# Will this change to a Trainium2 kernel pass its check?

The kernel runs 3 model parts in a row (retnet, t5enc, opt) on the 8 cores of one Trainium2 chip. It is written with Tile and Bass and kept as a source tree under src/, which a build step joins into one file. The check builds it, runs it in the instruction-level simulator with the race detector on, and compares the outputs with a reference. The source before the change passes.

## The change

~~~diff
--- a/src/retnet/layer.py
+++ b/src/retnet/layer.py
@@ -17,6 +17,7 @@
         env.stream.start()
         env.vectors.turn()
         self.angle_rows, self.angles, self.fade, self.res, self.turned = angle_rows, None, None, {}, {}
+        self.scaled = {}
         self.keys, self.values = [], []
     def place(self, c):
         return Place(c, c.index, c.index)
@@ -38,6 +39,7 @@
             start.append(tables.start_fade(env) if not start else None)
         extras = [lambda: residual_of(first), fade, lambda: residual_of(second), fade, lambda: env.consts.more(env)]
         yield from self.turn(second, BETWEEN, extras)
+        self.scaled_angles(second)
         for _ in env.vectors.groups[1:]:
             env.vectors.turn()
             yield BETWEEN
@@ -54,15 +56,20 @@
             if extras:
                 extras.pop(0)()
             yield wait
-        self.angles = self.angles or tables.angles(env, self.angle_rows)
-        cos, sin = tables.scaled_angles(env, self.angles[c], stats.along_rows(env, scale, c), c)
-        self.turned[c] = h, scale, cos, sin
+        self.turned[c] = h, scale
+    def scaled_angles(self, c):
+        if c not in self.scaled:
+            env = self.env
+            self.angles = self.angles or tables.angles(env, self.angle_rows)
+            along = stats.along_rows(env, self.turned[c][1], c)
+            self.scaled[c] = tables.scaled_angles(env, self.angles[c], along, c)
+        return self.scaled[c]
     def line(self, c, hand_over):
         env, place = self.env, self.place(c)
         yield lambda: len(self.keys) == c.index and c in self.turned
-        h, scale, cos, sin = self.turned[c]
+        h, scale = self.turned[c]
         env.before_send(56)
-        q, k, val, gate = yield from qkvg.run(env, h, scale, cos, sin, c)
+        q, k, val, gate = yield from qkvg.run(env, h, scale, lambda: self.scaled_angles(c), c)
         self.keys.append(k)
         self.values.append(val)
         env.before_send(12)
--- a/src/retnet/qkvg.py
+++ b/src/retnet/qkvg.py
@@ -3,7 +3,7 @@
 from src.common.linear import accumulate, tiles_by_token
 from src.common.weights import Rows
 from src.retnet import config
-def turned(env, name, area, h, cos, sin, chunk):
+def turned(env, name, area, h, angles, chunk):
     nc, n = env.nc, chunk.size
     yield from env.stream.wait([name])
     weight = env.stream.get(name)
@@ -13,6 +13,7 @@
         pairs = [(weight[:, k, first : config.DK : 2], h[:, k, :]) for k in range(KT)]
         accumulate(env, banks[-1][:, 0:n], pairs)
     even, odd = banks
+    cos, sin = angles()
     out = env.tile(f"{area}_{chunk.index}", [P, 2, n], BF)
     for i, (a, b, op) in enumerate(((even, odd, ALU.subtract), (odd, even, ALU.add))):
         left, right = env.tile("ret_turn", [P, n], F32), env.tile("ret_turn", [P, n], F32)
@@ -33,9 +34,9 @@
     yield from tiles_by_token(env, "lin", tokens, weight, config.DV, chunk.blocks, evacuate)
     env.stream.done(*weight.names)
     return out
-def run(env, h, scale, cos, sin, chunk):
-    q = yield from turned(env, "ret.q.0", "ret_q", h, cos, sin, chunk)
-    k = yield from turned(env, "ret.k.0", "ret_k", h, cos, sin, chunk)
+def run(env, h, scale, angles, chunk):
+    q = yield from turned(env, "ret.q.0", "ret_q", h, angles, chunk)
+    k = yield from turned(env, "ret.k.0", "ret_k", h, angles, chunk)
     val = yield from by_token(env, "ret.v", "ret_val", h, scale, ACT.Copy, chunk)
     gate = yield from by_token(env, "ret.g", "ret_gate", h, scale, ACT.Silu, chunk)
     return q, k, val, gate
--- a/src/retnet/tables.py
+++ b/src/retnet/tables.py
@@ -15,7 +15,7 @@
     out = {c: [] for c in config.CHUNKS}
     for rows in loaded:
         for c in config.CHUNKS:
-            turned = transpose_blocks(env, "wide", [rows[:, b.start // P, :] for b in c.blocks])
+            turned = transpose_blocks(env, "t5_turn", [rows[:, b.start // P, :] for b in c.blocks])
             tile = env.tile(f"ret_angles_{c.index}", [P, c.size], BF)
             copy(env, tile[:].rearrange("p (b q) -> p b q", q=P), turned)
             out[c].append(tile)
~~~

## Review

The diff moves transpose_blocks in src/retnet/tables.py from the tile name "wide" to "t5_turn" and, for the first chunk, calls the angle scaling later, after the banks of turned are filled. Where are the names t5_turn, wide and transpose_blocks used or placed in src?

~~~text
$ grep -rnE 't5_turn|"wide"|transpose_blocks' src
src/retnet/inputs.py:7:from src.common.transpose import transpose_blocks
src/retnet/inputs.py:24:            turned = transpose_blocks(env, "wide", [rows[:, q * P : (q + 1) * P] for q in range(k, k + HALF)])
src/retnet/inputs.py:41:        turned = transpose_blocks(env, "wide", [rows[:, j * P : (j + 1) * P] for j in range(J)])
src/retnet/tables.py:4:from src.common.transpose import transpose_blocks
src/retnet/tables.py:18:            turned = transpose_blocks(env, "wide", [rows[:, b.start // P, :] for b in c.blocks])
src/retnet/retention.py:6:from src.common.transpose import transpose_blocks
src/retnet/retention.py:43:        turned = transpose_blocks(env, "wide", [gated[:, e * P : (e + 1) * P] for e in range(config.KV_TILES)])
src/retnet/qkvg.py:12:        banks.append(env.bank("wide"))
src/common/transpose.py:3:def transpose_blocks(env, area, blocks):
src/common/output.py:6:from src.common.transpose import transpose_blocks
src/common/output.py:79:        turned = transpose_blocks(env, "wide", [mine[:, j, b.here] for j in range(J)])
src/common/project.py:22:            banks = [env.bank("wide") for _ in range(AT_ONCE)]
src/common/project.py:36:    bank = env.bank("wide")
src/common/attention.py:7:from src.common.transpose import transpose_blocks
src/common/attention.py:38:        copy(env, turned[tile][:, half, 0:sees, b.here], transpose_blocks(env, plan.banks, blocks))
src/layout.py:63:    "wide": (2, 1, 4),
src/layout.py:67:    "t5_turn": (6, 1, 2),
src/t5enc/plan.py:5:BEFORE_OPT = [("t5_bias", 2816, 4), *_line(0), *_line(1), ("t5_exp", 1536, 3), ("t5_turned", 9216, 1)]
~~~

The grep shows "wide" at src/layout.py:63 and "t5_turn" at line 67, and qkvg.py:12 takes banks of "wide". What do the tuples in src/layout.py mean, and which banks does "t5_turn" share with other names?

~~~text
$ cat -n src/layout.py | sed -n '1,80p'
1	from src.common.arena import stack
2	from src.opt import plan as opt
3	from src.opt.config import EPS as OPT_EPS
4	from src.retnet import plan as retnet
5	from src.retnet.config import EPS as RET_EPS, EPS_HEAD as RET_EPS_HEAD
6	from src.t5enc import plan as t5enc
7	from src.t5enc.config import EPS as T5_EPS
8	LIMIT = 212_800
9	EPSILONS = sorted({RET_EPS, RET_EPS_HEAD, T5_EPS, OPT_EPS})
10	_COMMON = [
11	    ("zeros", 256, 1),
12	    ("ones", 256, 1),
13	    ("ones32", 512, 1),
14	    ("ident", 256, 1),
15	    ("ident32", 512, 1),
16	    ("flip", 256, 1),
17	    ("flip32", 512, 1),
18	    ("vector_rows", 256, 2),
19	    ("vectors_0", 64, 1),
20	    ("vectors_1", 256, 1),
21	    ("vectors_2", 256, 1),
22	    ("exact_0", 32, 1),
23	    ("exact_1", 128, 1),
24	    ("exact_2", 128, 1),
25	    ("eps", 32, 2),
26	    ("dev_rows_0", 768, 1),
27	    ("dev_rows_2", 768, 1),
28	    ("stat_rows_0", 1536, 1),
29	    ("stat_rows_1", 1536, 1),
30	    ("stat_rows_2", 1536, 1),
31	    ("stat_row", 1536, 2),
32	    ("square_0", 1536, 1),
33	    ("square_1", 1536, 1),
34	    ("column_0", 32, 1),
35	    ("column_1", 32, 1),
36	    ("top", 32, 16),
37	    ("diag", 512, 1),
38	    ("scale_0", 1536, 1),
39	    ("scale_1", 1536, 1),
40	    *((f"send_{c}_{j}", 384 if c == 2 else 768, 1) for c in range(3) for j in range(2)),
41	    ("rows_out_0", 1536, 1),
42	    ("rows_out_1", 1536, 1),
43	    ("out_0", 1536, 1),
44	    ("out_1", 1536, 1),
45	    ("res_0", 3072, 1),
46	    ("res_1", 3072, 1),
47	    ("h_0", 12416, 1),
48	    ("met_0", 12288, 1),
49	]
50	_PARTS = [("part_0", 6144, 1), ("part_1", 6144, 1)]
51	SBUF, _at = stack(0, *_COMMON)
52	_parts, _end = stack(_at, *_PARTS)
53	_early, _early_end = stack(_at, *retnet.EARLY)
54	assert _early_end <= _end
55	_layers = [stack(_end, *areas) for areas in (retnet.AREAS, t5enc.AREAS, opt.AREAS)]
56	assert _layers[2][1] <= stack(_end, *t5enc.BEFORE_OPT)[1]
57	_second, LOW = stack(max(end for _, end in _layers), ("h_1", 12416, 1), ("met_1", 12288, 1))
58	for _areas in (_parts, _early, _second, *(areas for areas, _ in _layers)):
59	    SBUF |= _areas
60	LOW_LATE = _layers[2][1]
61	BANKS = {
62	    "lin": (0, 1, 2),
63	    "wide": (2, 1, 4),
64	    "ret_scores": (2, 1, 2),
65	    "ret_mix": (4, 1, 2),
66	    "t5_scores": (2, 2, 2),
67	    "t5_turn": (6, 1, 2),
68	    "opt_scores": (2, 1, 3),
69	    "opt_turn": (5, 1, 2),
70	    "small": (7, 1, 1),
71	}
72	def add_loads(stream, ins, t5_done):
73	    loads = opt.loads(ins)
74	    stream.add(retnet.loads(ins) + t5enc.loads(ins) + loads[: opt.EARLY], LOW)
75	    for load in loads[opt.EARLY :]:
76	        load.when = t5_done
77	    stream.add(loads[opt.EARLY :], LOW_LATE)
78	def vectors(ins):
79	    (first, second), (third, last) = retnet.vectors(ins), opt.vectors(ins)
80	    return [first, second + t5enc.vectors(ins) + third, last]
~~~

The grep shows the definition of transpose_blocks at src/common/transpose.py:3. How does it take its bank, with which type and shape, and how does it fill it?

~~~text
$ cat -n src/common/transpose.py | sed -n '1,30p'
1	from src.common.dims import P
2	from src.common.env import BF
3	def transpose_blocks(env, area, blocks):
4	    n, (p, f) = len(blocks), blocks[0].shape
5	    bank = env.bank(area, [P, 1024], BF)
6	    out = bank[0:f, 0 : n * p].rearrange("f (n p) -> f n p", p=p)
7	    for i, block in enumerate(blocks):
8	        env.transpose(out[:, i, :], block, env.consts.ident[0:p, 0:p])
9	    return out
~~~

The grep shows the only changed line of src/retnet/tables.py at line 18. What do angles and scaled_angles allocate and write, and on which engines?

~~~text
$ cat -n src/retnet/tables.py | sed -n '1,60p'
1	from src.common.dims import P
2	from src.common.env import ACT, ALU, BF, F32
3	from src.common.evac import copy
4	from src.common.transpose import transpose_blocks
5	from src.retnet import config
6	from concourse import mybir
7	BLOCKS = config.TOKENS // P
8	def load_angles(env):
9	    out = []
10	    for name in ("retnet_cos", "retnet_sin"):
11	        out.append(env.tile("trig_rows", [P, BLOCKS, P], BF))
12	        env.nc.sync.dma_start(out=out[-1][:], in_=env.ins[name].rearrange("(b p) f -> p b f", p=P))
13	    return out
14	def angles(env, loaded):
15	    out = {c: [] for c in config.CHUNKS}
16	    for rows in loaded:
17	        for c in config.CHUNKS:
18	            turned = transpose_blocks(env, "wide", [rows[:, b.start // P, :] for b in c.blocks])
19	            tile = env.tile(f"ret_angles_{c.index}", [P, c.size], BF)
20	            copy(env, tile[:].rearrange("p (b q) -> p b q", q=P), turned)
21	            out[c].append(tile)
22	    return out
23	def scaled_angles(env, tables, along, chunk):
24	    out = []
25	    for name, table in zip(("ret_cos", "ret_sin"), tables):
26	        tile = env.tile(f"{name}_{chunk.index}", [P, chunk.size], F32)
27	        env.nc.vector.tensor_tensor(tile[:], table[:], along, ALU.mult)
28	        out.append(tile)
29	    return out
30	def start_fade(env):
31	    nc = env.nc
32	    decay = env.tile("ret_bn", [P, 1], BF)
33	    nc.gpsimd.dma_start(out=decay[:], in_=env.ins["retnet_log_decay"][0:1].partition_broadcast(P))
34	    decay32 = env.tile("ret_bn", [P, 1], F32)
35	    nc.vector.tensor_copy(decay32[:], decay[:])
36	    gap = env.tile("fade_gap", [P, config.TOKENS], mybir.dt.int32)
37	    nc.gpsimd.iota(gap[:], pattern=[[1, config.TOKENS]], base=0, channel_multiplier=-1)
38	    out = env.tile("ret_fade", [P, config.TOKENS], F32)
39	    nc.vector.tensor_scalar(out[:], gap[:], 0.0, None, ALU.max)
40	    env.exp_table()
41	    nc.scalar.activation(out[:], out[:], ACT.Exp, scale=decay32[:])
42	    return out
43	def finish_fade(env, out):
44	    nc = env.nc
45	    nc.vector.tensor_scalar(out[:], out[:], config.KEY_SCALE, None, ALU.mult)
46	    nc.gpsimd.affine_select(
47	        out[:], out[:], pattern=[[1, config.TOKENS]], compare_op=ALU.is_ge, fill=0.0, base=0, channel_multiplier=-1
48	    )
49	    return out
~~~

Line 67 of src/layout.py gives "t5_turn" (6, 1, 2), line 70 gives "small" (7, 1, 1), and line 5 of src/common/transpose.py takes one bank per call. How do env.bank and BANKS read the tuple, and who takes "small"?

~~~text
$ grep -rnE 'BANKS|def bank|def tile\(|"small"|banks=|def stack|ret_angles|ret_turn|ret_cos|ret_sin|trig_rows|ret_fade|along_rows' src
src/main.py:33:        env = Env(tc, ctx, ins, outs, layout.SBUF, layout.BANKS)
src/retnet/layer.py:58:        cos, sin = tables.scaled_angles(env, self.angles[c], stats.along_rows(env, scale, c), c)
src/retnet/tables.py:11:        out.append(env.tile("trig_rows", [P, BLOCKS, P], BF))
src/retnet/tables.py:19:            tile = env.tile(f"ret_angles_{c.index}", [P, c.size], BF)
src/retnet/tables.py:25:    for name, table in zip(("ret_cos", "ret_sin"), tables):
src/retnet/tables.py:38:    out = env.tile("ret_fade", [P, config.TOKENS], F32)
src/retnet/mlp.py:15:        bank, pre = env.bank("lin"), env.tile("ret_turn", [P, n], F32)
src/retnet/plan.py:7:            [(f"ret_angles_{c}", 768, 2), (f"ret_cos_{c}", 1536, 1), (f"ret_sin_{c}", 1536, 1)],
src/retnet/plan.py:8:            [(f"ret_faded_{c}", blocks * 768, 1)],
src/retnet/plan.py:20:    Shared(_line(1, 6), [("trig_rows", 1536, 2)]),
src/retnet/plan.py:21:    ("ret_fade", 3072, 1),
src/retnet/plan.py:24:    Shared([("ret_turn", 1536, 3)], [("x_junk", 4096, 1)], [("fade_gap", 3072, 1)]),
src/retnet/retention.py:11:    out = env.tile(f"ret_faded_{chunk.index}", [P, last, chunk.size], BF)
src/retnet/qkvg.py:18:        left, right = env.tile("ret_turn", [P, n], F32), env.tile("ret_turn", [P, n], F32)
src/common/stats.py:5:def along_rows(env, column, chunk):
src/common/stats.py:6:    c, bank = env.consts, env.bank("small")
src/common/stats.py:14:    bank, row = env.bank("small"), env.tile("stat_row", [1, 1, chunk.size], F32)
src/common/stats.py:19:    bank = env.bank("small")
src/common/stats.py:47:            bank = env.bank("small")
src/common/arena.py:6:    def tile(self, shape, dtype, name):
src/common/arena.py:20:    def tile(self, area, shape, dtype, name=None):
src/common/arena.py:22:    def bank(self, area, shape=(P, 512), dtype=mybir.dt.float32, name=None):
src/common/arena.py:27:def stack(base, *rows):
src/common/vectors.py:17:        turned = env.bank("small", [P, 1024], BF)
src/common/env.py:22:    def tile(self, area, shape, dtype=BF, name=None):
src/common/env.py:24:    def bank(self, area, shape=(128, 512), dtype=F32, name=None):
src/layout.py:61:BANKS = {
src/layout.py:70:    "small": (7, 1, 1),
src/opt/norm.py:49:        bank = self.env.bank("small")
~~~

The grep for the bank names showed qkvg.py:12 taking "wide" banks before the moved call. In which order does turned in src/retnet/qkvg.py take banks, yield and read the angles, on the old source?

~~~text
$ cat -n src/retnet/qkvg.py | sed -n '1,45p'
1	from src.common.dims import KT, P
2	from src.common.env import ACT, ALU, BF, F32
3	from src.common.linear import accumulate, tiles_by_token
4	from src.common.weights import Rows
5	from src.retnet import config
6	def turned(env, name, area, h, cos, sin, chunk):
7	    nc, n = env.nc, chunk.size
8	    yield from env.stream.wait([name])
9	    weight = env.stream.get(name)
10	    banks = []
11	    for first in (0, 1):
12	        banks.append(env.bank("wide"))
13	        pairs = [(weight[:, k, first : config.DK : 2], h[:, k, :]) for k in range(KT)]
14	        accumulate(env, banks[-1][:, 0:n], pairs)
15	    even, odd = banks
16	    out = env.tile(f"{area}_{chunk.index}", [P, 2, n], BF)
17	    for i, (a, b, op) in enumerate(((even, odd, ALU.subtract), (odd, even, ALU.add))):
18	        left, right = env.tile("ret_turn", [P, n], F32), env.tile("ret_turn", [P, n], F32)
19	        nc.vector.tensor_tensor(left[:], a[:, 0:n], cos[:], ALU.mult)
20	        nc.vector.tensor_tensor(right[:], b[:, 0:n], sin[:], ALU.mult)
21	        nc.vector.tensor_tensor(out[:, i, :], left[:], right[:], op)
22	    env.stream.done(name)
23	    yield 0
24	    return out
25	def by_token(env, name, area, h, scale, func, chunk):
26	    weight = Rows(env.stream, name, KT, 8)
27	    out = env.tile(f"{area}_{chunk.index}", [P, len(chunk.blocks), config.DV], BF)
28	    def evacuate(i, block, bank):
29	        if func != ACT.Copy:
30	            env.other_table()
31	        env.nc.scalar.activation(out[:, i, :], bank, func, scale=scale[:, i : i + 1])
32	    tokens = lambda block: [h[:, k, block.here] for k in range(KT)]
33	    yield from tiles_by_token(env, "lin", tokens, weight, config.DV, chunk.blocks, evacuate)
34	    env.stream.done(*weight.names)
35	    return out
36	def run(env, h, scale, cos, sin, chunk):
37	    q = yield from turned(env, "ret.q.0", "ret_q", h, cos, sin, chunk)
38	    k = yield from turned(env, "ret.k.0", "ret_k", h, cos, sin, chunk)
39	    val = yield from by_token(env, "ret.v", "ret_val", h, scale, ACT.Copy, chunk)
40	    gate = yield from by_token(env, "ret.g", "ret_gate", h, scale, ACT.Silu, chunk)
41	    return q, k, val, gate
~~~

The diff moves the making of the angles inside src/retnet/layer.py from turn to a later method. Which yields, orders and chunks surround turn and line in the source before the change?

~~~text
$ cat -n src/retnet/layer.py | sed -n '1,80p'
1	from src.common import output, project, residual, stats
2	from src.common.dims import J, P
3	from src.common.env import BF
4	from src.common.exchange import Place
5	from src.retnet import config, inputs, mlp, qkvg, retention, tables
6	BETWEEN = 4000
7	class Layer:
8	    def __init__(self, env):
9	        self.env = env
10	        first, second = config.CHUNKS
11	        env.vectors.load(env.nc.sync)
12	        self.rows = {first: inputs.load_blocks(env, first)}
13	        env.stream.start(2)
14	        angle_rows = tables.load_angles(env)
15	        env.stream.start(2)
16	        self.rows[second] = inputs.load_blocks(env, second)
17	        env.stream.start()
18	        env.vectors.turn()
19	        self.angle_rows, self.angles, self.fade, self.res, self.turned = angle_rows, None, None, {}, {}
20	        self.keys, self.values = [], []
21	    def place(self, c):
22	        return Place(c, c.index, c.index)
23	    def inputs(self):
24	        env = self.env
25	        env.before_send(0)
26	        first, second = config.CHUNKS
27	        yield from self.turn(first, 0, ())
28	        core = env.nc.gpsimd.partition_id()
29	        own = {c: inputs.load_own(env, c, core) for c in config.CHUNKS}
30	        for _ in env.vectors.groups[1:]:
31	            env.vectors.load(env.nc.gpsimd)
32	        yield 2 * BETWEEN
33	        def residual_of(c):
34	            self.res[c] = inputs.own_features(env, c, own[c])
35	        def fade(start=[]):
36	            if start:
37	                self.fade = tables.finish_fade(env, start[0])
38	            start.append(tables.start_fade(env) if not start else None)
39	        extras = [lambda: residual_of(first), fade, lambda: residual_of(second), fade, lambda: env.consts.more(env)]
40	        yield from self.turn(second, BETWEEN, extras)
41	        for _ in env.vectors.groups[1:]:
42	            env.vectors.turn()
43	            yield BETWEEN
44	    def turn(self, c, between, extras):
45	        env, extras = self.env, list(extras)
46	        h = env.exchange.feature_view(self.place(c))
47	        steps = inputs.turn(env, h, c, self.rows[c], between)
48	        while True:
49	            try:
50	                wait = next(steps)
51	            except StopIteration as end:
52	                scale = end.value
53	                break
54	            if extras:
55	                extras.pop(0)()
56	            yield wait
57	        self.angles = self.angles or tables.angles(env, self.angle_rows)
58	        cos, sin = tables.scaled_angles(env, self.angles[c], stats.along_rows(env, scale, c), c)
59	        self.turned[c] = h, scale, cos, sin
60	    def line(self, c, hand_over):
61	        env, place = self.env, self.place(c)
62	        yield lambda: len(self.keys) == c.index and c in self.turned
63	        h, scale, cos, sin = self.turned[c]
64	        env.before_send(56)
65	        q, k, val, gate = yield from qkvg.run(env, h, scale, cos, sin, c)
66	        self.keys.append(k)
67	        self.values.append(val)
68	        env.before_send(12)
69	        yield lambda: self.fade is not None and c in self.res
70	        mix = yield from retention.run(env, q, self.keys, self.values, gate, self.fade, c)
71	        res = self.res[c]
72	        arrivals = yield from project.partial(env, "ret.o", mix, 2, place, c)
73	        scale = yield from residual.add_and_send(env, place, arrivals, res, res, "ret.g_m", config.EPS, c)
74	        env.before_send(19)
75	        arrivals = yield from mlp.run(env, h, scale, place, c)
76	        out = env.tile(f"out_{c.index}", [P, J, c.size], BF)
77	        yield from residual.add(env, place, arrivals, res, out)
78	        hand_over(out)
79	        yield 20_000
80	        yield from output.deliver(env, out, c, 0, 20_000)
~~~

With the diff, angles() can run after the first banks of turned, and its trig_rows tiles can then stay live longer; src/retnet/plan.py:20 shares them with _line(1, 6). Hazards: trig_rows overwritten, bank 7 shared with "small" (PSUM), SBUF areas, and waits across engines. Which names lie in that shared area?

~~~text
$ cat -n src/retnet/plan.py | sed -n '1,60p'
1	from src.common.arena import Shared
2	from src.common.dims import KT
3	from src.common.weights import by_rows, rows
4	def _line(c, blocks):
5	    return [
6	        Shared(
7	            [(f"ret_angles_{c}", 768, 2), (f"ret_cos_{c}", 1536, 1), (f"ret_sin_{c}", 1536, 1)],
8	            [(f"ret_faded_{c}", blocks * 768, 1)],
9	            [(f"ret_mixT_{c}", 3072, 1)],
10	        ),
11	        (f"ret_q_{c}", 1536, 1),
12	        (f"ret_k_{c}", 1536, 1),
13	        (f"ret_val_{c}", 3072, 1),
14	        (f"ret_gate_{c}", 3072, 1),
15	        Shared([(f"ret_mix_{c}", 2048, 3)], [(f"ret_hid_{c}", 3072, 1)], [(f"ret_own_{c}", 1536, 1)]),
16	        (f"ret_cols_{c}", 32, 4),
17	    ]
18	AREAS = [
19	    *_line(0, 3),
20	    Shared(_line(1, 6), [("trig_rows", 1536, 2)]),
21	    ("ret_fade", 3072, 1),
22	    ("ret_gated", 1024, 2),
23	    ("ret_bn", 32, 4),
24	    Shared([("ret_turn", 1536, 3)], [("x_junk", 4096, 1)], [("fade_gap", 3072, 1)]),
25	]
26	EARLY = [("x_rows", 4096, 3)]
27	def loads(ins):
28	    w = {k.removeprefix("retnet_w_"): v for k, v in ins.items() if k.startswith("retnet_w_")}
29	    return (
30	        by_rows("ret.q", w["q"], KT)
31	        + by_rows("ret.k", w["k"], KT)
32	        + by_rows("ret.v", w["v"], 8)
33	        + by_rows("ret.g", w["g"], 8)
34	        + by_rows("ret.o", w["o"], 2)
35	        + by_rows("ret.up", w["up"], 8)
36	        + by_rows("ret.down", w["down"], 2)
37	    )
38	def vectors(ins):
39	    return [(["ret.g_a"], rows(ins["retnet_g_a"]))], [(["ret.g_m"], rows(ins["retnet_g_m"]))]
~~~

The grep shows the tile, bank and stack functions in src/common/arena.py. Does the arena order two names that overlap in bytes or banks, such as "t5_turn" and "small" at bank 7, or only two tiles of one name?

~~~text
$ cat -n src/common/arena.py | sed -n '1,60p'
1	from concourse import mybir
2	from src.common.dims import BANK, P
3	class Area:
4	    def __init__(self, pool, base, slot, count):
5	        self.pool, self.base, self.slot, self.count, self.turn = pool, base, slot, count, 0
6	    def tile(self, shape, dtype, name):
7	        size = mybir.dt.size(dtype)
8	        for n in shape[1:]:
9	            size *= n
10	        assert size <= self.slot, (name, size, self.slot)
11	        at = self.base + self.turn % self.count * self.slot
12	        self.turn += 1
13	        return self.pool.tile(list(shape), dtype, name=name, offset=at)
14	class Arena:
15	    def __init__(self, tc, ctx, sbuf, banks):
16	        self.pool = pool = ctx.enter_context(tc.sbuf_pool(name="arena", bufs=1))
17	        psum = ctx.enter_context(tc.psum_pool(name="banks", bufs=1))
18	        self.sbuf = {k: Area(pool, *v) for k, v in sbuf.items()}
19	        self.banks = {k: Area(psum, first * BANK, width * BANK, n) for k, (first, width, n) in banks.items()}
20	    def tile(self, area, shape, dtype, name=None):
21	        return self.sbuf[area].tile(shape, dtype, name or area)
22	    def bank(self, area, shape=(P, 512), dtype=mybir.dt.float32, name=None):
23	        return self.banks[area].tile(shape, dtype, name or area)
24	class Shared:
25	    def __init__(self, *lists):
26	        self.lists = lists
27	def stack(base, *rows):
28	    out = {}
29	    for row in rows:
30	        if isinstance(row, Shared):
31	            stacks = [stack(base, *rows) for rows in row.lists]
32	            for areas, _ in stacks:
33	                out |= areas
34	            base = max(end for _, end in stacks)
35	            continue
36	        name, slot, count = row
37	        assert slot % 32 == 0, name
38	        out[name] = (base, slot, count)
39	        base += slot * count
40	    return out, base
~~~

Line 6 of src/common/stats.py takes the "small" bank in along_rows, which for the first chunk now runs after the first projection. What does along_rows return, what does it read, and how long does its bank stay in use?

~~~text
$ cat -n src/common/stats.py | sed -n '1,60p'
1	from src.common.dims import CORES, D, J, P
2	from src.common.env import ALU, BF, F32
3	from src.common.linear import accumulate
4	from src.common.roots import inverse_root
5	def along_rows(env, column, chunk):
6	    c, bank = env.consts, env.bank("small")
7	    for i, b in enumerate(chunk.blocks):
8	        diag = env.tile("diag", [P, P], F32)
9	        env.nc.vector.tensor_scalar(diag[:], c.ident32[:], column[:, i : i + 1], None, ALU.mult)
10	        env.matmul(bank[:, b.here], c.ones32[:], diag[:])
11	    return bank[:, 0 : chunk.size]
12	def sum_rows(env, tiles, chunk):
13	    env.exchange.claim(env.exchange.row_buffer())
14	    bank, row = env.bank("small"), env.tile("stat_row", [1, 1, chunk.size], F32)
15	    accumulate(env, bank[0:1, 0 : chunk.size], [(env.consts.ones[:, 0:1], tile) for tile in tiles])
16	    env.nc.vector.tensor_copy(row[:, 0, :], bank[0:1, 0 : chunk.size])
17	    return row
18	def total(env, every, chunk):
19	    bank = env.bank("small")
20	    env.matmul(bank[:, 0 : chunk.size], env.consts.ones32[0:CORES, :], every[:, 0, :])
21	    return bank[:, 0 : chunk.size]
22	def squares(env, x, chunk):
23	    square = env.tile(f"square_{chunk.index}", [P, J, chunk.size], BF)
24	    env.nc.vector.tensor_tensor(square[:], x, x, ALU.mult)
25	    return [square[:, j, :] for j in range(J)]
26	class Scale:
27	    def __init__(self, env, every, eps, chunk):
28	        self.env, self.every, self.eps, self.chunk = env, every, eps, chunk
29	        self.made = {}
30	    def inverse_root(self, out, source):
31	        inverse_root(self.env, out, source, 1.0 / D, self.eps)
32	    def with_tile(self):
33	        line = self.line()
34	        return self.made["line"], line
35	    def line(self):
36	        if "line" not in self.made:
37	            self.made["line"] = self.env.tile(f"scale_{self.chunk.index}", [P, self.chunk.size], F32)
38	            self.inverse_root(self.made["line"][:], total(self.env, self.every, self.chunk))
39	        return self.made["line"][:]
40	    def column(self, block, rows):
41	        env = self.env
42	        if "column" not in self.made:
43	            self.made["column"] = env.tile(f"column_{self.chunk.index}", [P, 4], F32)
44	        out = self.made["column"]
45	        if block not in self.made:
46	            n = self.made[block] = len(self.made) % 4
47	            bank = env.bank("small")
48	            env.matmul(bank[rows, 0:1], self.every[:, 0, block.here], env.consts.ones32[0:CORES, 0:1])
49	            self.inverse_root(out[rows, n : n + 1], bank[rows, 0:1])
50	        n = self.made[block]
51	        return out[rows, n : n + 1]
~~~

stats.py:6-11 returns its bank 7; arena.py:11-13 only passes an offset. plan.py:20 puts trig_rows over bytes 0 to 3072 of _line(1, 6), so over ret_angles_1 and ret_cos_1; tables.py:16-20 transposes each row tile before its overlay. How does env.py forward allocations, before_send and transpose?

~~~text
$ cat -n src/common/env.py | sed -n '1,80p'
1	from concourse import mybir
2	from src.common.arena import Arena
3	from src.common.section import Sections
4	from src.common.costs import PE_COLUMN, PE_FLOOR, WARM, WARM_PART, WARM_SPARE
5	BF = mybir.dt.bfloat16
6	F32 = mybir.dt.float32
7	ALU = mybir.AluOpType
8	ACT = mybir.ActivationFunctionType
9	LN_EXP = "natural_log_exp_and_others"
10	class Env:
11	    def __init__(self, tc, ctx, ins, outs, sbuf, banks):
12	        self.tc, self.nc, self.ins, self.outs = tc, tc.nc, ins, outs
13	        self.arena, self.sections = Arena(tc, ctx, sbuf, banks), Sections(self)
14	        self.consts = self.vectors = self.stream = self.exchange = self.results = None
15	        self.turn, self.in_partial, self.t5_done = 0, False, False
16	        self.now = 0.0
17	        self.last = None
18	        self.fabric = 0.0
19	        self.expected = []
20	        self.act_table = None
21	        self.line = None
22	    def tile(self, area, shape, dtype=BF, name=None):
23	        return self.arena.tile(area, shape, dtype, name)
24	    def bank(self, area, shape=(128, 512), dtype=F32, name=None):
25	        return self.arena.bank(area, shape, dtype, name)
26	    def either(self):
27	        self.turn += 1
28	        return self.turn % 2 == 0
29	    def exp_table(self):
30	        if self.act_table != LN_EXP:
31	            self.act_table = LN_EXP
32	            self.nc.scalar.preload_act_table_set(LN_EXP)
33	    def other_table(self):
34	        self.act_table = None
35	    def before_send(self, microseconds):
36	        self.line.left = microseconds * 1e3
37	    def matmul(self, out, lhsT, rhs, start=True, stop=True):
38	        passes = 4 if rhs.dtype == F32 else 1
39	        self.now += max(PE_FLOOR, rhs.free_size() * passes * PE_COLUMN)
40	        made = self.nc.tensor.matmul(out, lhsT=lhsT, rhs=rhs, start=start, stop=stop)
41	        self.last = made.ins.name
42	        return made
43	    def keep_warm(self, idle):
44	        count = int((idle * WARM_PART - WARM_SPARE) / (WARM * PE_COLUMN))
45	        if count > 0:
46	            bank = self.bank("lin")
47	        for _ in range(count):
48	            self.nc.tensor.matmul(bank[:, 0:WARM], lhsT=self.consts.zeros[:, 0:128], rhs=self.consts.zeros[:], start=True, stop=True)
49	    def transpose(self, out, block, identity):
50	        self.now += PE_FLOOR
51	        self.last = self.nc.tensor.transpose(out, block, identity).ins.name
~~~

The diff leaves the call of inputs.turn at layer.py:47 as it is. What do the steps in src/retnet/inputs.py allocate between their yields, which bank or area stays held over a yield, and which of them could lie on trig_rows at plan.py:20?

~~~text
$ cat -n src/retnet/inputs.py | sed -n '1,60p'
1	from concourse import bass
2	from src.common.costs import EVACUATE
3	from src.common.dims import D, FS, J, KT, P
4	from src.common.env import ACT, ALU, BF, F32
5	from src.common.evac import copy
6	from src.common.roots import inverse_root
7	from src.common.transpose import transpose_blocks
8	from src.retnet import config
9	HALF = KT // 2
10	def load_blocks(env, chunk):
11	    x, out = env.ins["retnet_x"], []
12	    for b in chunk.blocks:
13	        rows = env.tile("x_rows", [P, x.shape[1]], BF)
14	        env.nc.sync.dma_start(out=rows[:], in_=x[b.start : b.stop, :])
15	        out.append(rows)
16	    return out
17	def turn(env, every, chunk, blocks, between):
18	    nc = env.nc
19	    squares = env.tile(f"ret_cols_{chunk.index}", [P, len(blocks)], F32)
20	    for i, (b, rows) in enumerate(zip(chunk.blocks, blocks)):
21	        junk = env.tile("x_junk", [P, rows.shape[1]], BF)
22	        nc.scalar.activation(junk[:], rows[:], ACT.Square, accum_out=squares[:, i : i + 1])
23	        for k in (0, HALF):
24	            turned = transpose_blocks(env, "wide", [rows[:, q * P : (q + 1) * P] for q in range(k, k + HALF)])
25	            gain = env.vectors.columns("ret.g_a", k, HALF).unsqueeze(2).broadcast_to([P, HALF, P])
26	            nc.vector.tensor_tensor(every[:, k : k + HALF, b.here], turned, gain, ALU.mult)
27	            yield between
28	    scale = env.tile(f"ret_cols_{chunk.index}", [P, len(blocks)], F32)
29	    inverse_root(env, scale[:], squares[:], 1.0 / D, config.EPS)
30	    yield EVACUATE
31	    return scale
32	def load_own(env, chunk, core):
33	    rows = env.tile(f"ret_own_{chunk.index}", [P, len(chunk.blocks), FS], BF)
34	    x = env.ins["retnet_x"][chunk.start : chunk.stop, bass.ds(core * FS, FS)]
35	    env.nc.gpsimd.dma_start(out=rows[:], in_=x.rearrange("(b p) f -> p b f", p=P))
36	    return rows
37	def own_features(env, chunk, own):
38	    out = env.tile(f"res_{chunk.index}", [P, J, chunk.size], F32)
39	    for i, b in enumerate(chunk.blocks):
40	        rows = own[:, i, :]
41	        turned = transpose_blocks(env, "wide", [rows[:, j * P : (j + 1) * P] for j in range(J)])
42	        copy(env, out[:, :, b.here], turned)
43	    return out
~~~

env.py:22-25 forwards tiles and banks, and env.py:49-51 issues the transpose and updates env.now and env.last; inputs.py:17-31 allocates ret_cols and x_junk, neither over trig_rows by plan.py:16-24. The wait logic of Tile, the sections and the weight stream were not read. Does the changed kernel pass the check?

## Verdict

1. The change makes the angle tables on first use, after the even and odd projections (qkvg.py:10-15), and puts their transposes on "t5_turn". The second chunk gets its tables right after its turn.
2. PSUM: even and odd stay live in "wide", banks 2 to 5 (layout.py:63). "wide" has 4 slots, so four transposes there would have come round onto them. "t5_turn" is banks 6 and 7 (layout.py:67), clear of both.
3. Bank 7 is also "small". Each transpose is copied out at once (tables.py:18-20), and along_rows takes bank 7 afterwards. Its result is read by the two products of tables.py:25-27 before a yield. The readers in stats.py:14-17 and 47-49 also finish without a yield; total (18-21) returns its bank. vectors.py:17 and opt/norm.py:49 were not opened; this stays open with little weight.
4. SBUF: trig_rows lies on bytes 0 to 3072 of line 1 (plan.py:4-20), under ret_angles_1 and ret_cos_1. Each row tile is transposed for both chunks before the later second-chunk tile overlays it, and ret_own_1 starts at 13824. ret_faded_0 and ret_mixT_0 belong to the retention step, after qkvg.run.
5. Queues: the tensor engine now meets the q projection before the transposes. The weight load likely does not wait on the tables, but the stream was not read; open, small weight.
6. Values: the cached tables use the same inputs. The heaviest risk, banks 2 to 5, is avoided, so the kernel likely passes.

Forecast: passes.

## The check

~~~text
tile_stack_retnet_t5enc_opt.py: 49 modules, 1957 lines
Relative error of output 0 in the simulator: 4.507e-03
Relative error of output 1 in the simulator: 6.092e-03
Relative error of output 2 in the simulator: 7.601e-03
1 passed
~~~

## What the pass rests on

The kernel passed, which does not show why. The diff's "t5_turn" choice keeps four transposes out of the four "wide" banks. How does lib/concourse/tile.py treat a new tile over bytes of one that is still read later: wait, refusal or bad read?

~~~text
$ grep -rnE 'waiting for tile slot|potentially conflicting|def tile\(|def release|overlap|offset=|released' lib/concourse/tile.py
(library or docs, not printed)
~~~

The projection can meet the transposes with even and odd live where line(first) reaches qkvg.py:16 before scaled_angles(second) in inputs. Where in src are sections, lines and the generators inputs() and line() driven?

~~~text
$ grep -rnE '\.inputs\(|\.line\(|next\(|class |\.left|env\.now|def wait' src
src/retnet/headnorm.py:5:class HeadNorm:
src/retnet/layer.py:7:class Layer:
src/retnet/layer.py:52:                wait = next(steps)
src/retnet/mlp.py:20:            nc.vector.tensor_tensor(pre[:], bank[:, 0:n], scale.line(), ALU.mult)
src/schedule.py:16:    one = [line(first, c, (0, c), None, lambda l, _, give, c=c: l.line(c, give)) for c in CHUNKS]
src/schedule.py:17:    two = [line(second, c, (1, c), (0, c), lambda l, x, give, c=c: l.line(c, x, give)) for c in CHUNKS]
src/schedule.py:19:    three = [line(third, c, None, start, lambda l, x, _, c=c: l.line(c, x)) for c in OPT_CHUNKS]
src/schedule.py:21:    lines = [("inputs", first.inputs()), *named("opt", three), *named("retnet", one), *named("t5enc", two)]
src/common/stats.py:26:class Scale:
src/common/stats.py:33:        line = self.line()
src/common/section.py:4:class Sections:
src/common/section.py:9:    def next(self):
src/common/section.py:13:        env, nc, (pe, act, dve) = self.env, self.env.nc, self.next()
src/common/section.py:30:        env, nc, (pe, act, dve) = self.env, self.env.nc, self.next()
src/common/section.py:40:        env, nc, (pe, act, dve) = self.env, self.env.nc, self.next()
src/common/output.py:16:class Dram:
src/common/output.py:26:class Sbuf(Dram):
src/common/output.py:46:class Results:
src/common/output.py:83:        i = next(i for i, b in enumerate(blocks) if b.start <= start < b.stop)
src/common/output.py:88:    env.fabric = max(env.fabric, env.now) + TAKES * chunk.size / 384
src/common/output.py:93:    env.fabric = max(env.fabric, env.now) + TAKES * chunk.size / 384
src/common/arena.py:3:class Area:
src/common/arena.py:14:class Arena:
src/common/arena.py:24:class Shared:
src/common/dims.py:11:class Block:
src/common/dims.py:22:class Chunk:
src/common/stream.py:11:class Load:
src/common/stream.py:28:class WeightStream:
src/common/stream.py:56:        return self.env.now >= self.next_time() and self.begin_next()
src/common/stream.py:59:        time = max(self.next, env.fabric, env.now)
src/common/stream.py:60:        env.expected = sorted(t for t in env.expected if t > env.now - PACE)
src/common/stream.py:66:        return time if stock >= STOCK else min(time, max(self.next + OVERDUE, env.now))
src/common/stream.py:67:    def begin_next(self):
src/common/stream.py:71:        self.next = env.now + load.lasts
src/common/stream.py:76:        return self.begin_next()
src/common/stream.py:78:        at = next(i for i, load in enumerate(self.waiting) if load.name == name)
src/common/stream.py:105:    def wait(self, names):
src/common/project.py:15:        env.exchange.expect(env.now + CORES * len(moving) * n * PE_COLUMN)
src/common/weave.py:4:class Soon(float):
src/common/weave.py:6:class Arrival(float):
(91 lines in all)
~~~

The grep pointed to lib/concourse/tile.py:1581 for the tile method; it did not show the treatment of overlap itself. src/schedule.py:21 joins inputs and the lines. What does that method say of offset, release and overwritten tiles?

~~~text
$ cat -n lib/concourse/tile.py | sed -n '1581,1660p'
(library or docs, not printed)
~~~

The grep showed the wait method at src/common/stream.py:105 and that pace at line 56 compares env.now with next_time() before begin_next. When does the wait for "ret.q.0" end?

~~~text
$ cat -n src/common/stream.py | sed -n '50,125p'
50	            return low if low + size <= head else None
51	        return tail if tail + size <= head else None
52	    def start(self, most=None):
53	        while most != 0 and self.issue():
54	            most = most and most - 1
55	    def pace(self):
56	        return self.env.now >= self.next_time() and self.begin_next()
57	    def next_time(self):
58	        env = self.env
59	        time = max(self.next, env.fabric, env.now)
60	        env.expected = sorted(t for t in env.expected if t > env.now - PACE)
61	        lasts = self.waiting[0].lasts if self.waiting else 0.0
62	        for expected in env.expected:
63	            if expected < time + lasts:
64	                time = max(time, expected + PACE)
65	        stock = sum(load.size for load in self.live if not load.touched)
66	        return time if stock >= STOCK else min(time, max(self.next + OVERDUE, env.now))
67	    def begin_next(self):
68	        env = self.env
69	        if not (load := self.issue()):
70	            return False
71	        self.next = env.now + load.lasts
72	        dep = mybir.DependencyInfo(mybir.DependencyClass.Sync, mybir.DependencyReason.DATA)
73	        env.tc.add_manual_dep(load.section, env.last, dep, reason="pace of the loads")
74	        return True
75	    def hurry(self):
76	        return self.begin_next()
77	    def insert(self, name, loads):
78	        at = next(i for i, load in enumerate(self.waiting) if load.name == name)
79	        self.waiting[at:at] = loads
80	    def issue(self):
81	        if not self.waiting or not self.waiting[0].when():
82	            return None
83	        if self.waiting[0].place:
84	            load = self.waiting.pop(0)
85	            load.tile = load.place()
86	            return self.begin(load)
87	        if (at := self.find(self.waiting[0])) is None:
88	            return None
89	        load = self.waiting.pop(0)
90	        load.at = at
91	        self.live.append(load)
92	        load.tile = self.pool.tile(list(load.source.shape), BF, name=load.name.replace(".", "_"), offset=at)
93	        return self.begin(load)
94	    def begin(self, load):
95	        env, done = self.env, self.done_sems[self.begun % len(self.done_sems)]
96	        self.begun += 1
97	        with env.tc.tile_critical(name="load", done={(done, 16): [load.tile]}) as load.section:
98	            env.nc.sync.dma_start(out=load.tile[:], in_=load.source).then_inc(done, 16)
99	        return load
100	    def get(self, name):
101	        self.loads[name].touched = True
102	        tile = self.loads[name].tile
103	        assert tile is not None, f"{name} is not loaded yet: a load before it is still in use"
104	        return tile
105	    def wait(self, names):
106	        ready = lambda: all(self.loads[n].tile is not None for n in names)
107	        if not ready():
108	            ready.__doc__ = f"loads {names}"
109	            yield ready
110	    def done(self, *names):
111	        for name in names:
112	            self.loads[name].uses -= 1
113	        while self.live and self.live[0].uses == 0:
114	            self.live.pop(0)
~~~

The joins in src/schedule.py:21 are known but not the rule of choice among them. What do the docs say on a tile slot that is taken again while the older tile is read later in program order?

~~~text
$ grep -rnE 'waiting for tile slot|tile slot|release[sd]? |deadlock' docs
(library or docs, not printed)
~~~

The reads showed that waiting on a load ends once its tile is placed, that issue() keeps no link to the angle tables, and that docs/trainium-docs/programming-models/02-tile.md:281 says that, inside one pool, writing over the bytes of a tile taken before is held until the users of that tile are through. The lines on who runs next were not read. Does the kernel need banks outside "wide" for the transposes?

The bank area "t5_turn" keeps the four angle transposes off the two "wide" banks that hold even and odd. With "wide" and its four slots, the third and fourth transposes take the slots of even and odd. Those tiles are released only after the products at qkvg.py, which read cos and sin, and these come from the transposes. The transposes then wait for the release, the release for the products and the products for the transposes. Tile's scheduler should find this cycle at the build.

~~~diff
--- a/src/retnet/tables.py
+++ b/src/retnet/tables.py
@@ -15,7 +15,7 @@
     out = {c: [] for c in config.CHUNKS}
     for rows in loaded:
         for c in config.CHUNKS:
-            turned = transpose_blocks(env, "t5_turn", [rows[:, b.start // P, :] for b in c.blocks])
+            turned = transpose_blocks(env, "wide", [rows[:, b.start // P, :] for b in c.blocks])
             tile = env.tile(f"ret_angles_{c.index}", [P, c.size], BF)
             copy(env, tile[:].rearrange("p (b q) -> p b q", q=P), turned)
             out[c].append(tile)
~~~

Likely a deadlock at the build: Tile's scheduler should report instructions or a tile slot of the "wide" banks waiting for ever, before the simulator runs, because the third transpose waits for the release of even.

~~~text
tile_stack_retnet_t5enc_opt.py: 49 modules, 1957 lines
E   concourse.bass_interp.DeadlockException: Deadlock detected!
E   Tile ret_o_1_733 (needed by I-19341, InstRemoteWaitInc from src/common/stream.py:97) is waiting for a slot of tag 'offset=151008 bytes=8192 bufs=1 align_bytes=32' of pool 'arena' (bufs=1); all of that tag's slots are held by ret_q_0_139.
E   Tile wide_343 (needed by I-344, InstMatmult from src/common/env.py:51) is waiting for a slot of tag 'offset=8192 bytes=2048 bufs=1 align_bytes=32' of pool 'banks' (bufs=1); all of that tag's slots are held by wide_297.
E   If the tiles on a line above must be live at the same time, raise bufs= for their tag or give some of them another tag.
E   If tiles on the same bytes must be live at the same time, give one of them other bytes, for example with offset= or a larger ring window.
Core 0 deadlocked waiting for tile slot ret_o_1_733 (space=SB, bytes=1048576, tag=Some("offset=151008 bytes=8192 bufs=1 align_bytes=32_arena_95")) in I-19341
Core 0 deadlocked waiting for tile slot wide_343 (space=PSUM, bytes=262144, tag=Some("offset=8192 bytes=2048 bufs=1 align_bytes=32_banks_98")) in I-344
(cores stuck: [0]; every core's waits and its program are in check.log)
1 failed
~~~

## Why

The change passes with the four angle transposes of src/retnet/tables.py on "t5_turn", banks 6 and 7, while even and odd in src/retnet/qkvg.py hold two of the four "wide" banks. The products that read even and odd also need cos and sin, made from those transposes. With "wide" put back at that one line, the build deadlocked: wide_343, needed at src/common/env.py:51, waited for a slot held by wide_297. By the slot count the third transpose comes round to even's bank; the message itself does not name even. It also lists ret_o_1_733 waiting for ret_q_0_139, which no run isolates. Here, four angle transposes on "wide" failed when issued between the even and odd projections and their products, and held when issued before those projections or moved to "t5_turn".

Read before the verdict: src/layout.py:1-80, src/common/transpose.py:1-30, src/retnet/tables.py:1-60, src/retnet/qkvg.py:1-45, src/retnet/layer.py:1-80, src/retnet/plan.py:1-60, src/common/arena.py:1-60, src/common/stats.py:1-60, src/common/env.py:1-80, src/retnet/inputs.py:1-60.
